# Will this change to a Trainium2 kernel pass its check?

The kernel runs 3 model parts in a row (eva02, sana, gemma270) on the 8 cores of one Trainium2 chip. It is written with Tile and Bass and kept as a source tree under src/, which a build step joins into one file. The check builds it, runs it in the instruction-level simulator with the race detector on, and compares the outputs with a reference. The source before the change passes.

## The change

~~~diff
--- a/src/common/arena.py
+++ b/src/common/arena.py
@@ -1,7 +1,7 @@
 from concourse import mybir
 F32, BF16 = mybir.dt.float32, mybir.dt.bfloat16
 SLOT, SLOTS = 7168, 14
-SIZES = {"consts": 5120, "rows": 5120, "cache": 34816, "land": 19200, "work": 48128, "ring": SLOTS * SLOT}
+SIZES = {"consts": 5696, "rows": 5120, "cache": 34816, "land": 19200, "work": 47552, "ring": SLOTS * SLOT}
 REGIONS, TOTAL = {}, 0
 for _name, _size in SIZES.items():
     REGIONS[_name] = (TOTAL, _size)
--- a/src/common/env.py
+++ b/src/common/env.py
@@ -10,13 +10,14 @@
         self.tc, self.arena, self.ins, self.nc = tc, arena, ins, tc.nc
         self.lanes, self.stream, self.consts = Lanes(tc), Stream(tc, arena), Consts(tc, arena)
         e, s, g = (lambda n: ins["eva02_" + n]), (lambda n: ins["sana_" + n]), (lambda n: ins["gemma270_" + n])
-        self.vec_a = Vectors(tc, arena, "vec_a", 1856, [("e_" + n, e(n)) for n in ("g_a", "b_a", "g_m", "b_m", "g_hid", "b_hid", "b_q", "b_k", "b_v")]
+        self.vec_n = Vectors(tc, arena, "vec_n", 3392, [("e_" + n, e(n)) for n in ("g_a", "b_a")])
+        self.vec_a = Vectors(tc, arena, "vec_a", 1856, [("e_" + n, e(n)) for n in ("g_m", "b_m", "g_hid", "b_hid", "b_q", "b_k", "b_v")]
                              + [("g_" + n, g(n)) for n in ("g_a", "g_a2", "g_m", "g_m2", "g_qn", "g_kn")] + [("g_" + n, g(n)[0, :]) for n in ("cos", "sin")])
         self.vec_b = Vectors(tc, arena, "vec_b", 2624, [("s_" + n, s(n)) for n in ("g_a", "b_a", "g_m", "b_m", "b_q", "b_mup")])
         self.rows = RowBias(tc, arena, "rows", "rows", 0, 2496, [
             ("e_b_down", 0, 0, e("b_down")), ("s_b_mdown", 0, 1344, s("b_mdown")), ("e_b_up", 32, 0, e("b_up")), ("s_b_v", 32, 1344, s("b_v")),
             ("e_b_o", 64, 0, e("b_o")), ("s_b_o", 64, 1344, s("b_o")), ("e_b_gate", 96, 0, e("b_gate")), ("s_b_k", 96, 1344, s("b_k"))])
-        self.sems, self.norms = {}, {n: scratch(arena, n, 3392 + 256 * i) for i, n in enumerate(NORMS)}
+        self.sems, self.norms = {}, {n: scratch(arena, n, 4160 + 256 * i) for i, n in enumerate(NORMS)}
     def sem(self, name):
         if name not in self.sems:
             self.sems[name] = self.tc.alloc_semaphore(name)
--- a/src/common/stream.py
+++ b/src/common/stream.py
@@ -8,9 +8,15 @@
         self.filled = [tc.alloc_semaphore(f"filled{i}") for i in range(SLOTS)]
         self.level = [0] * SLOTS
         self.slots = [arena.place(f"slot{i}", [128, SLOT // 2], BF16, "ring", i * SLOT) for i in range(SLOTS)]
+        self.fences = {}
         self.loads, self.issued, self.taken, self.credit, self.target = [], 0, 0, {}, {}
     def add(self, loads):
         self.loads += loads
+    def fence(self, name):
+        self.fences[name] = len(self.loads)
+    def lift(self, name, s, lane, count):
+        del self.fences[name]
+        self.pump(s, after=(lane, count))
     def slot(self, n):
         return self.slots[n % SLOTS]
     def view(self, n):
@@ -26,7 +32,7 @@
     def pump(self, s, upto=None, after=None):
         if after:
             self.nc.sync.wait_ge(after[0].sem, after[1])
-        while self.issued < min(upto or len(self.loads), len(self.loads)):
+        while self.issued < min([upto or len(self.loads), len(self.loads), *self.fences.values()]):
             n = self.issued
             if n >= SLOTS:
                 if n - SLOTS not in self.credit:
--- a/src/common/vectors.py
+++ b/src/common/vectors.py
@@ -11,8 +11,7 @@
         self.landed, self.total = tc.alloc_semaphore(name), 0
     def load(self, s, queue, clear):
         if clear:
-            n = s.dve.sig(self.nc.vector.memset(self.rows[:], 0.0))
-            queue.wait_ge(s.dve.sem, n)
+            queue.wait_ge(s.dve.sem, s.dve.sig(self.nc.vector.memset(self.rows[:], 0.0)))
         s.uses(self.rows)
         for key, vec in self.entries:
             at, full = self.col[key], vec.shape[0] // 128
@@ -24,7 +23,7 @@
                 self.total += 16
     def transpose(self, s, ident, ready, bank):
         s.pe.wait_dma(self.landed, self.total)
-        s.pe.wait(s.dve, ready)
+        s.pe.wait(s.dve, max(ready, s.dve.n))
         ps = self.arena.bank16(bank)[:, 0:self.n]
         n = s.pe.sig(self.nc.tensor.transpose(ps, self.rows[0:self.n, :], ident[0:self.n, 0:self.n]))
         s.dve.wait(s.pe, n)
--- a/src/eva02/attention.py
+++ b/src/eva02/attention.py
@@ -8,9 +8,10 @@
     warm = lambda bank, n: spin(env.nc, s, env.arena, bank, env.consts.ident, t["raw"][:, K, 0:512], n, [])
     for u in ((K, 0), (K, 1), (Q, 0)):
         pr.matmuls(u, range(4))
-    for u in ((K, 0), (K, 1), (Q, 0)):
-        pr.finish(u, range(4, 8))
+    pr.finish((K, 0), range(4, 8))
+    pr.finish((K, 1), range(4, 8))
     pr.turn((K, 0))
+    pr.finish((Q, 0), range(4, 8))
     pr.turn((K, 1))
     env.stream.pump(s, 14, after=(s.pe, pr.last))
     pr.matmuls((V, 0), range(4))
@@ -41,22 +42,17 @@
     mx.read[3] = [pr.read["val", 0]]
     s.pe.wait(*pr.turned[Q, 1])
     mx.prepare(0)
+    rows = mx.rows(0, 6)
     mix.open(0, mx.read[0] + mx.read[1])
     warm(7, 3)
-    rows = mx.rows(0, 6)
-    warm(7, 4)
     s.pe.wait(*pr.read["val", 1])
     def between(r):
         mx.unit(4 + r // 2, r % 2, 3)
-        if r < 2:
-            warm(4, 2)
     end = mix.chunk(0, 2, rows, between)
     mx.prepare(1)
-    s.pe.wait(*mix.s_read[0][0])
-    warm(0, 4)
+    rows = mx.rows(1, 6)
     mix.open(1, [])
-    rows = mx.rows(1, 6)
-    warm(7, 4)
+    warm(7, 3)
     mix.divide(0, 2, end, on_act=False)
     end = mix.chunk(1, 3, rows, between=lambda r: warm(7, 2) if r < 2 else None)
     for i in range(2):
--- a/src/eva02/hidden.py
+++ b/src/eva02/hidden.py
@@ -1,5 +1,6 @@
 from src.common.ops import ADD, FN, MULT, SUB
 from src.common.turn import Turner
+from src.common.warm import spin
 def scalars(env, s, t):
     nc, m = env.nc, (env.norms["e_h"], env.norms["e_p"])
     s.dve.sig(nc.vector.tensor_copy(t["stat_all"][:, 0], t["stat"][:]))
@@ -30,6 +31,7 @@
 def down_partner(env, s, t):
     nc, ar = env.nc, env.arena
     m, ready = scalars(env, s, t)
+    spin(nc, s, ar, 6, env.consts.ident, t["h2T"][:].rearrange("p a b -> p (a b)")[:, 0:512], 14, [])
     par = turned(env, s, t, 1, m[1], ready[1], [4, 5], [], (s.act, s.dve))
     par.pair(0)
     par.pair(1)
@@ -38,6 +40,8 @@
     for k in range(11):
         if k % 3 == 0:
             loads.append(env.stream.take(s))
+            if k == 0:
+                env.stream.lift("stats", s, s.pe, s.pe.n)
         if k % 2 == 0 and k // 2 + 2 < 6:
             par.pair(k // 2 + 2)
         elif k % 2:
@@ -52,7 +56,7 @@
     s.hold(s.act, s.act.sig(nc.scalar.copy(t["part_out"][:, 0:512], ar.bank(0))), t["part_out"], ar.pairs[0])
     s.dve.wait(s.pe, last[1])
     s.hold(s.dve, s.dve.sig(nc.vector.tensor_copy(t["part_out"][:, 512:1024], ar.bank(1))), t["part_out"], ar.pairs[0])
-    s.uses(t["hid"], t["hidT"], env.consts.half, env.vec_a.cols, *ar.pairs[2:])
+    s.uses(t["h2T"], t["hid"], t["hidT"], env.consts.half, env.vec_a.cols, *ar.pairs[2:])
     return loads
 def down_own(env, s, t, loads):
     last = {}
--- a/src/eva02/mlp_in.py
+++ b/src/eva02/mlp_in.py
@@ -28,9 +28,9 @@
     nc, ar, xh, v, pair = env.nc, env.arena, t["xh"], env.vec_a, env.arena.pairs[0]
     q = [norm.apply(xh[:, i * 256:i * 256 + 256], pair[:, i * 256:i * 256 + 256]) for i in range(4)]
     tiles = [(xh[:, k * 128:k * 128 + 128], q[k // 2], v("e_g_m", k), v("e_b_m", k), t["h2T"][:, k, :]) for k in range(8)]
-    got = Turner(nc, s, ar, env.consts.ident, tiles, [2, 3], lanes=(s.act, s.dve)).all()
-    for x in got[-1], got[-3]:
-        s.hold(*x, t["h2T"], ar.pairs[1])
+    got = Turner(nc, s, ar, env.consts.ident, tiles, [2, 3, 6, 7], lanes=(s.act, s.dve)).all()
+    for i, x in enumerate(got[1::2]):
+        s.hold(*x, t["h2T"], ar.pairs[(1, 1, 3, 3)[i]])
     s.act.wait(*q[3])
     a = s.act.sig(nc.scalar.copy(t["x2"][:], pair[:, :]))
     s.hold(s.act, a, pair, t["x2"])
--- a/src/eva02/own_norm.py
+++ b/src/eva02/own_norm.py
@@ -3,28 +3,30 @@
 from src.common.warm import spin
 def run(env, s, t, g):
     nc, c, x, xh = env.nc, env.consts, t["x_own"], t["xh"]
+    nc.scalar.preload_act_table_set("abs_reciprocal_sqrt_and_small")
     nc.sync.dma_start(out=x[:], in_=g("x")[:, :]).then_inc(env.sem("x_own"), 16)
+    env.vec_n.load(s, nc.scalar, False)
     c.load(nc.scalar)
-    env.vec_a.load(s, nc.scalar, True)
+    for i, n in enumerate(("cos", "sin")):
+        nc.scalar.dma_start(out=t["angles"][:, i], in_=g(n)[:, :].rearrange("(t p) c -> p t c", p=128)).then_inc(env.sem("angles"), 16)
     env.stream.pump(s, 1)
-    for i, n in enumerate(("cos", "sin")):
-        nc.sync.dma_start(out=t["angles"][:, i], in_=g(n)[:, :].rearrange("(t p) c -> p t c", p=128)).then_inc(env.sem("angles"), 16)
-    env.vec_b.load(s, nc.scalar, True)
-    env.rows.load(nc.scalar)
-    nc.scalar.preload_act_table_set("abs_reciprocal_sqrt_and_small")
+    env.vec_a.load(s, nc.sync, True)
+    env.vec_b.load(s, nc.sync, True)
+    env.rows.load(nc.sync)
     ready = c.make(s)
     norm = RowNorm(env, s, "e_a", 1e-6)
     s.dve.wait_dma(env.sem("x_own"), 16)
     norm.chunk(x[:, 0:512])
     norm.chunk(x[:, 512:1024])
     norm.finish()
-    v = env.vec_a
+    v = env.vec_n
     v.transpose(s, c.ident, ready, 7)
     s.act.wait(s.dve, v.ready)
     s.dve.wait(s.dve, v.ready)
+    before = [(s.dve, s.dve.n)]
     quarters = [norm.apply(xh[:, i * 256:i * 256 + 256], x[:, i * 256:i * 256 + 256]) for i in range(4)]
     tiles = [(xh[:, k * 128:k * 128 + 128], quarters[k // 2], v("e_g_a", k), v("e_b_a", k), (t["hT_a"], t["hT_b"])[k // 4][:, k % 4, :]) for k in range(8)]
-    got = Turner(nc, s, env.arena, c.ident, tiles, [0, 1, 2, 3], lanes=(s.act, s.dve)).all()
+    got = Turner(nc, s, env.arena, c.ident, tiles, [0, 1, 2, 3], before, lanes=(s.act, s.dve)).all()
     for k in (1, 3, 5, 7):
         s.hold(*got[k], (t["hT_a"], t["hT_b"])[k // 4])
     s.uses(x, xh, t["angles"], env.rows.tile, *(env.arena.pairs[i] for i in (0, 1, 3)))
@@ -35,7 +37,8 @@
     for i in range(2):
         for h in range(2):
             n = s.pool.sig(nc.gpsimd.tensor_copy(ex[:, i, :, h], t["angles"][:, i].unsqueeze(3).to_broadcast([128, 8, 32, 2])))
-    spin(nc, s, ar, 6, c.ident, c.half[:].rearrange("p a b -> p (a b)"), 8, [])
+    spin(nc, s, ar, 6, c.ident, c.half[:].rearrange("p a b -> p (a b)"), 10, [])
+    env.vec_a.transpose(s, c.ident, 0, 7)
     env.vec_b.transpose(s, c.ident, 0, 7)
     s.pe.wait(s.pool, n)
     for i in range(2):
@@ -45,6 +48,6 @@
         s.act.wait(s.pe, p)
         a = s.act.sig(nc.scalar.copy(t["trig"][:, i], ar.bank16(4 + i)))
     nc.scalar.preload_act_table_set("natural_log_exp_and_others")
-    spin(nc, s, ar, 6, c.ident, t["expand"][:, 0, 0:512], 24, [])
+    spin(nc, s, ar, 6, c.ident, t["expand"][:, 0, 0:512], 30, [])
     s.uses(t["expand"], t["angles"], t["trig"], c.half, ar.pairs[2], ar.pairs[3])
 
--- a/src/eva02/plan.py
+++ b/src/eva02/plan.py
@@ -9,7 +9,7 @@
     "probs": ([128, 6, 2, 512], BF16, "work", 23552),
     "recip": ([128, 512], F32, "work", 35840),
     "x_own": ([128, 1024], BF16, "work", 39936),
-    "xh": ([128, 1024], BF16, "work", 41984),
+    "xh": ([128, 1024], BF16, "work", 37888),
     "hT_a": ([128, 4, 128], BF16, "work", 44032),
     "hT_b": ([128, 4, 128], BF16, "work", 45056),
     "x2": ([128, 1024], F32, "work", 0),
--- a/src/gemma270/mlp.py
+++ b/src/gemma270/mlp.py
@@ -1,4 +1,4 @@
-from src.common.ops import ADD, FN, MULT, X
+from src.common.ops import ADD, FN, MULT
 from src.gemma270.project import bc
 from src.gemma270.rms import rstd, scale
 def norm(env, s, t):
@@ -45,11 +45,16 @@
     return s.dve.sig(nc.vector.tensor_copy(t["part"][:], ar.bank(5)[:, 0:80]))
 def final(env, s, t):
     nc, ar, v, y = env.nc, env.arena, env.vec_a, t["y_sum"]
-    n = s.dve.sig(nc.vector.tensor_reduce(out=y[:].rearrange("p k c -> p (k c)"), in_=t["parts"][:].rearrange("p r f -> p f r"), axis=X, op=ADD))
-    s.dve.wait(s.dve, n)
-    n = s.dve.sig(nc.vector.tensor_tensor(out=t["sq"][:], in0=y[:].rearrange("p k c -> p (k c)"), in1=y[:].rearrange("p k c -> p (k c)"), op=MULT))
+    for r in range(8):
+        x = nc.tensor.matmul(ar.bank(7)[:, 0:80], env.consts.ident, t["parts"][:, r, :], start=r == 0, stop=r == 7)
+    p = s.pe.sig(x)
+    s.dve.wait(s.pe, p)
+    s.act.wait(s.pe, p)
+    s.dve.sig(nc.vector.tensor_copy(y[:].rearrange("p k c -> p (k c)"), ar.bank(7)[:, 0:80]))
+    s.act.wait(s.dve, s.dve.n)
+    n = s.act.sig(nc.scalar.activation(out=t["sq"][:], in_=ar.bank(7)[:, 0:80], func=FN.Square))
     sq = t["sq"][:].rearrange("p (k c) -> p k c", k=5)
-    r = rstd(env, s, [sq[:, k] for k in range(5)], 6, t["r_m"][:], 640, (s.dve, n))
+    r = rstd(env, s, [sq[:, k] for k in range(5)], 6, t["r_m"][:], 640, (s.act, n))
     g = v.cols[:, v.col["g_g_m2"]:v.col["g_g_m2"] + 5].unsqueeze(2)
     tmp = t["h_n"][:].rearrange("p (k c) -> p k c", k=5)
     n = scale(env, s, y[:], y[:], bc(t["r_m"][:].unsqueeze(1), [128, 5, 16]), bc(g, [128, 5, 16]), tmp, r)
--- a/src/gemma270/plan.py
+++ b/src/gemma270/plan.py
@@ -8,12 +8,12 @@
     ("p_T", [128, 2, 18, 4], BF16), ("sums", [128, 8], F32), ("mix_g", [128, 4, 2, 2], BF16), ("r_o", [128, 2], F32),
     ("y_n", [128, 10], F32), ("x2_g", [128, 5, 2], F32), ("r_m", [128, 16], F32),
     ("h_n", [128, 80], F32), ("h2_g", [128, 5, 16], BF16), ("ge", [128, 2, 16], F32), ("hid_g", [128, 2, 16], BF16),
-    ("part", [128, 80], F32), ("y_sum", [128, 5, 16], F32), ("out_T", [128, 5, 16], BF16),
+    ("part", [128, 80], BF16), ("y_sum", [128, 5, 16], F32), ("out_T", [128, 5, 16], BF16),
     ("out_g", [128, 640], BF16),
 ]
 def plan():
     out = {"KT": ([128, 2, 2, 2176], BF16, "cache", 17408), "V": ([128, 2, 17, 256], BF16, "cache", 0),
-           "x_in": ([128, 8, 10], BF16, "land", 15712), "x2_all": ([128, 8, 10], F32, "land", 15872), "parts": ([128, 8, 80], F32, "land", 16192)}
+           "x_in": ([128, 8, 10], BF16, "land", 15712), "x2_all": ([128, 8, 10], F32, "land", 15872), "parts": ([128, 8, 80], BF16, "land", 16192)}
     at = 39808
     for name, shape, dt in SMALL:
         size = 4 if dt == F32 else 2
--- a/src/gemma270/project.py
+++ b/src/gemma270/project.py
@@ -16,16 +16,16 @@
     nc, ar, h = env.nc, env.arena, t["h"]
     (a, wa), (b, wb), (c, wkv) = (env.stream.take(s) for _ in range(3))
     s.pe.wait(s.dve, ready)
-    for k in range(5):
-        v = nc.tensor.matmul(ar.bank(2)[0:2, 0:256], h[:, k, :], wkv[:, 1, k, :], start=k == 0, stop=k == 4)
-    p_v = s.pe.sig(v)
     for m in range(10):
         for k in range(5):
             w = (wa[:, k] if k < 3 else wb[:, k - 3])[:, m * 128:m * 128 + 128] if m < 8 else wkv[:, 0, k, m % 2 * 128:m % 2 * 128 + 128]
             v = nc.tensor.matmul(ar.bank(1)[:, 2 * m:2 * m + 2], w, h[:, k, :], start=k == 0, stop=k == 4)
     p = s.pe.sig(v)
+    for k in range(5):
+        v = nc.tensor.matmul(ar.bank(2)[0:2, 0:256], h[:, k, :], wkv[:, 1, k, :], start=k == 0, stop=k == 4)
+    p_v = s.pe.sig(v)
     for n in (a, b, c):
-        env.stream.give(s, n, p)
+        env.stream.give(s, n, p_v)
     s.act.wait(s.pe, p)
     q = s.act.sig(nc.scalar.activation(out=t["sq_qk"][:], in_=ar.bank(1)[:, 0:20], func=FN.Square))
     s.act.wait(s.pe, p_v)
--- a/src/sana/attend.py
+++ b/src/sana/attend.py
@@ -31,10 +31,12 @@
         cols = slice(n * 384, n * 384 + 384)
         env.rows.open(c.ones, ar.bank(5 + n)[:, 0:384], "s_b_o", cols)
         nc.tensor.matmul(ar.bank(5 + n)[:, 0:384], c.ident, t["y"][:, cols], start=False, stop=False)
-    spin(nc, s, ar, 4, c.ident, t["hT_s"][:].rearrange("p a b -> p (a b)")[:, 0:512], 4, [])
-def gather_states(env, s, t):
+    spin(nc, s, ar, 4, c.ident, t["hT_s"][:].rearrange("p a b -> p (a b)")[:, 0:512], 6, [])
+def gather_states(env, s, t, free):
     nc, ar, bd = env.nc, env.arena, t["bd"]
     ps = ar.bank(3)[:, 0:297].rearrange("p (j f) -> p j f", f=33)
+    for w in free:
+        s.pe.wait(*w)
     for r in range(8):
         v = nc.tensor.matmul(ar.bank(3)[:, 0:297], env.consts.ident, t["every"][:, r, :], start=r == 0, stop=r == 7)
     p = s.pe.sig(v)
--- a/src/sana/enter.py
+++ b/src/sana/enter.py
@@ -16,9 +16,10 @@
     s.act.wait(s.dve, a)
     c = s.act.sig(nc.scalar.copy(x[:, 1024:1152], x[:, 0:128]))
     s.hold(s.act, c, x)
+    before = [(s.act, s.act.n), (s.dve, s.dve.n)]
     q = [norm.apply(xh[:, i * 256:i * 256 + 256], x[:, i * 256:i * 256 + 256]) for i in range(4)]
     tiles = [(xh[:, k % 8 * 128:k % 8 * 128 + 128], q[k % 8 // 2], v("s_g_a", k), v("s_b_a", k), t["hT_s"][:, k, :]) for k in range(9)]
-    return Turner(nc, s, ar, env.consts.ident, tiles, [6, 7, 3], [(s.act, s.act.n), (s.dve, s.dve.n)], lanes=(s.act, s.dve)).all()
+    return Turner(nc, s, ar, env.consts.ident, tiles, [6, 7, 3], before, lanes=(s.act, s.dve)).all()
 def keys_values(env, s, t, h):
     nc, ar, c = env.nc, env.arena, env.consts
     for w in h[0:1] + h[5:6]:
--- a/src/sana/layer.py
+++ b/src/sana/layer.py
@@ -5,13 +5,14 @@
 def attention(env, s, t):
     q = attend.query(env, s, t)
     attend.open_residual(env, s, t)
-    cache.turn_keys(env, s, t, 2, [4])
+    free = cache.turn_keys(env, s, t, 2, [3, 4], lanes=(s.act, s.dve))
+    bd = attend.gather_states(env, s, t, free)
+    env.stream.lift("states", s, s.pe, s.pe.n)
     hand.prepare(env, s, t)
-    bd = attend.gather_states(env, s, t)
     mx = attend.mix(env, s, t, q, bd)
     norm = mlp.out_projection(env, s, t, mx)
-    cache.turn_keys(env, s, t, 3, [0, 1, 2], [(s.dve, s.dve.n)])
-    h2, x3 = mlp.second_norm(env, s, t, norm)
+    free = cache.turn_keys(env, s, t, 3, [0, 1, 2])
+    h2, x3 = mlp.second_norm(env, s, t, norm, free)
     for x in h2[-1], h2[-2]:
         s.hold(*x, t["h2T_s"])
     s.hold(*x3, t["x3"])
@@ -41,6 +42,7 @@
             src = env.arena.bank((6, 7, 0)[n])[:, 0:384]
             v = lane.sig(nc.scalar.copy(t["part_s"][:, cols], src) if lane is s.act else nc.vector.tensor_copy(t["part_s"][:, cols], src))
             s.hold(lane, v, t["part_s"], env.arena.pairs[3], env.arena.pairs[0])
+        nc.scalar.preload_act_table_set("abs_reciprocal_sqrt_and_small")
         s.hold(*own[11], env.arena.pairs[1], env.arena.pairs[0])
         s.hold(*par[11], env.arena.pairs[1], env.arena.pairs[2], t["hidT_s"])
         s.uses(t["h2T_s"], t["h2T_s_par"], env.vec_b.cols)
--- a/src/sana/mlp.py
+++ b/src/sana/mlp.py
@@ -15,13 +15,13 @@
     for n, _ in loads:
         env.stream.give(s, n, p)
     norm.finish()
+    spin(nc, s, ar, 0, env.consts.ident, t["mixT"][:].rearrange("p a b -> p (a b)")[:, 0:512], 4, [])
     return norm
-def second_norm(env, s, t, norm):
+def second_norm(env, s, t, norm, free):
     nc, ar, xh, v = env.nc, env.arena, t["xh_s"], env.vec_b
-    spin(nc, s, ar, 3, env.consts.ident, t["mixT"][:].rearrange("p a b -> p (a b)")[:, 0:512], 6, [(s.act, s.act.n), (s.dve, s.dve.n - 4)])
     q = [norm.apply(xh[:, n * 384:n * 384 + 384], ar.bank(5 + n)[:, 0:384]) for n in range(3)]
     tiles = [(xh[:, k * 128:k * 128 + 128], q[k // 3], v("s_g_m", k), v("s_b_m", k), t["h2T_s"][:, k, :]) for k in range(9)]
-    got = Turner(nc, s, ar, env.consts.ident, tiles, [3, 4], lanes=(s.act, s.dve)).all()
+    got = Turner(nc, s, ar, env.consts.ident, tiles, [3, 4, 0, 1, 2], free, lanes=(s.act, s.dve)).all()
     s.act.wait(*q[2])
     for n in range(3):
         a = s.act.sig(nc.scalar.copy(t["x3"][:, n * 384:n * 384 + 384], ar.bank(5 + n)[:, 0:384]))
--- a/src/schedule.py
+++ b/src/schedule.py
@@ -16,10 +16,13 @@
     st.add(gemma_loads.keys(g, 0))
     st.add(eva[10:])
     st.add(gemma_loads.keys(g, 1))
-    st.add(sana[:9])
+    st.add(sana[:5])
+    st.fence("stats")
+    st.add(sana[5:9])
     st.add(gemma_loads.keys(g, 2))
     st.add(sana[9:12])
     st.add(gemma_loads.keys(g, 3))
+    st.fence("states")
     st.add(sana[12:])
     st.add(gemma_loads.weights(g))
 def run(env, outs):
@@ -34,7 +37,7 @@
         y0.store(ex)
         sana_layer.mlp_sections(env, t, ex)
         y1.send(ex)
+        y1.store(ex)
         gemma_layer.attention_section(env, t, ex)
-        y1.store(ex)
         gemma_layer.mlp_sections(env, t, ex, outs[2])
 
~~~

## Review

The change touches the arena sizes, the vector loads, the stream fences, the norms and several layer files. src/common/stream.py should show how pump, take, give and credit work before the change, since the change adds fences there.

~~~text
$ cat -n src/common/stream.py | sed -n '1,63p'
1	from src.common.arena import BF16, SLOTS, SLOT
2	class Load:
3	    def __init__(self, shape, parts):
4	        self.shape, self.parts = shape, parts
5	class Stream:
6	    def __init__(self, tc, arena):
7	        self.nc, self.arena = tc.nc, arena
8	        self.filled = [tc.alloc_semaphore(f"filled{i}") for i in range(SLOTS)]
9	        self.level = [0] * SLOTS
10	        self.slots = [arena.place(f"slot{i}", [128, SLOT // 2], BF16, "ring", i * SLOT) for i in range(SLOTS)]
11	        self.loads, self.issued, self.taken, self.credit, self.target = [], 0, 0, {}, {}
12	    def add(self, loads):
13	        self.loads += loads
14	    def slot(self, n):
15	        return self.slots[n % SLOTS]
16	    def view(self, n):
17	        shape = self.loads[n].shape
18	        size = 1
19	        for d in shape:
20	            size *= d
21	        flat = self.slot(n)[:, 0:size]
22	        if len(shape) == 1:
23	            return flat
24	        names = " ".join("abc"[:len(shape)])
25	        return flat.rearrange(f"p ({names}) -> p {names}", **dict(zip("abc", shape)))
26	    def pump(self, s, upto=None, after=None):
27	        if after:
28	            self.nc.sync.wait_ge(after[0].sem, after[1])
29	        while self.issued < min(upto or len(self.loads), len(self.loads)):
30	            n = self.issued
31	            if n >= SLOTS:
32	                if n - SLOTS not in self.credit:
33	                    return
34	                lane, count = self.credit[n - SLOTS]
35	                if lane is not None:
36	                    self.nc.sync.wait_ge(lane.sem, count)
37	            view = self.view(n)
38	            for pick, src in self.loads[n].parts:
39	                self.nc.sync.dma_start(out=pick(view), in_=src).then_inc(self.filled[n % SLOTS], 16)
40	                self.level[n % SLOTS] += 16
41	            self.target[n] = self.level[n % SLOTS]
42	            s.uses(self.slot(n))
43	            self.issued += 1
44	    def take(self, s):
45	        n = self.taken
46	        self.taken += 1
47	        s.pe.wait_dma(self.filled[n % SLOTS], self.target[n])
48	        s.late.append((self.slot(n), lambda: n in self.credit))
49	        return n, self.view(n)
50	    def give(self, s, n, count):
51	        self.credit[n] = (s.pe, count)
52	        s.hold(s.pe, count, self.slot(n))
53	        self.pump(s)
54	    def settle(self):
55	        self.credit = {n: (None, 0) for n in self.credit}
56	def by_rows(src, k0, k1, pick=lambda v: v, cols=None, step=1):
57	    src = src[:, :] if cols is None else src[:, cols]
58	    out = []
59	    for k in range(k0, k1, step):
60	        n = min(step, k1 - k)
61	        part = src[k * 128:(k + n) * 128, :].rearrange("(k p) c -> p k c", k=n)
62	        out.append((lambda v, a=k - k0, b=k - k0 + n: pick(v)[:, a:b], part))
63	    return out
~~~

The stream file shows take reads self.target[n], so a fenced load must be issued before its take. Every non-empty line of src/common/vectors.py should show how load and transpose count.

~~~text
$ grep -rnE . src/common/vectors.py
1:from src.common.ops import BF16, F32
2:class Vectors:
3:    def __init__(self, tc, arena, name, at, entries):
4:        self.nc, self.arena, self.entries, self.col, n = tc.nc, arena, entries, {}, 0
5:        for key, vec in entries:
6:            self.col[key] = n
7:            n += -(-vec.shape[0] // 128)
8:        self.n = n
9:        self.rows = arena.place(name + "_rows", [128, 128], BF16, "consts", at + 512)
10:        self.cols = arena.place(name + "_cols", [128, 128], F32, "consts", at)
11:        self.landed, self.total = tc.alloc_semaphore(name), 0
12:    def load(self, s, queue, clear):
13:        if clear:
14:            n = s.dve.sig(self.nc.vector.memset(self.rows[:], 0.0))
15:            queue.wait_ge(s.dve.sem, n)
16:        s.uses(self.rows)
17:        for key, vec in self.entries:
18:            at, full = self.col[key], vec.shape[0] // 128
19:            if full:
20:                queue.dma_start(out=self.rows[at:at + full, :], in_=vec[0:full * 128].rearrange("(k p) -> k p", p=128)).then_inc(self.landed, 16)
21:                self.total += 16
22:            if vec.shape[0] % 128:
23:                queue.dma_start(out=self.rows[at + full:at + full + 1, 0:vec.shape[0] % 128], in_=vec[full * 128:].unsqueeze(0)).then_inc(self.landed, 16)
24:                self.total += 16
25:    def transpose(self, s, ident, ready, bank):
26:        s.pe.wait_dma(self.landed, self.total)
27:        s.pe.wait(s.dve, ready)
28:        ps = self.arena.bank16(bank)[:, 0:self.n]
29:        n = s.pe.sig(self.nc.tensor.transpose(ps, self.rows[0:self.n, :], ident[0:self.n, 0:self.n]))
30:        s.dve.wait(s.pe, n)
31:        s.uses(self.rows, self.cols)
32:        self.ready = s.dve.sig(self.nc.vector.tensor_copy(self.cols[:, 0:self.n], ps))
33:        return self.ready
34:    def __call__(self, key, k=0):
35:        return self.cols[:, self.col[key] + k:self.col[key] + k + 1]
~~~

src/eva02/attention.py in full should show what guarded banks 0, 4 and 7 and the warm spins, since the change removes several spins and one wait and moves the rows and finish lines.

~~~text
$ cat -n src/eva02/attention.py | sed -n '1,66p'
1	from src.common.warm import spin
2	from src.eva02.mixing import Mixing
3	from src.eva02.project import K, Q, V, Projections
4	from src.eva02.scores import Maxima
5	from src.gemma270 import cache
6	def run(env, s, t):
7	    pr, mx, mix = Projections(env, s, t), Maxima(env, s, t), Mixing(env, s, t)
8	    warm = lambda bank, n: spin(env.nc, s, env.arena, bank, env.consts.ident, t["raw"][:, K, 0:512], n, [])
9	    for u in ((K, 0), (K, 1), (Q, 0)):
10	        pr.matmuls(u, range(4))
11	    for u in ((K, 0), (K, 1), (Q, 0)):
12	        pr.finish(u, range(4, 8))
13	    pr.turn((K, 0))
14	    pr.turn((K, 1))
15	    env.stream.pump(s, 14, after=(s.pe, pr.last))
16	    pr.matmuls((V, 0), range(4))
17	    pr.turn((Q, 0))
18	    pr.finish((V, 0), range(4, 8))
19	    pr.matmuls((Q, 1), range(4))
20	    for u in ((K, 0), (K, 1), (Q, 0)):
21	        s.pe.wait(*pr.turned[u])
22	    mx.unit(0, 0, 0, [pr.read[K, 1]])
23	    mx.unit(0, 1, 1, [pr.read[V, 0], pr.read[Q, 0]])
24	    pr.finish((Q, 1), range(4, 8))
25	    mx.unit(1, 0, 0)
26	    pr.matmuls((V, 1), range(4))
27	    pr.turn((Q, 1), on_pool=True)
28	    mx.unit(1, 1, 1)
29	    pr.finish((V, 1), range(4, 8))
30	    env.stream.give(s, pr.load, pr.last)
31	    cache.load_values(env, s, t, s.pe, pr.last)
32	    mx.unit(2, 0, 0)
33	    pr.values(0, 6, pr.free[6])
34	    mx.unit(2, 1, 1)
35	    pr.values(1, 4, [pr.read[V, 1], pr.read[Q, 1]])
36	    s.pe.wait(*pr.free[7][0])
37	    mx.unit(3, 0, 0)
38	    warm(7, 3)
39	    mx.unit(3, 1, 1)
40	    warm(7, 4)
41	    mx.read[3] = [pr.read["val", 0]]
42	    s.pe.wait(*pr.turned[Q, 1])
43	    mx.prepare(0)
44	    mix.open(0, mx.read[0] + mx.read[1])
45	    warm(7, 3)
46	    rows = mx.rows(0, 6)
47	    warm(7, 4)
48	    s.pe.wait(*pr.read["val", 1])
49	    def between(r):
50	        mx.unit(4 + r // 2, r % 2, 3)
51	        if r < 2:
52	            warm(4, 2)
53	    end = mix.chunk(0, 2, rows, between)
54	    mx.prepare(1)
55	    s.pe.wait(*mix.s_read[0][0])
56	    warm(0, 4)
57	    mix.open(1, [])
58	    rows = mx.rows(1, 6)
59	    warm(7, 4)
60	    mix.divide(0, 2, end, on_act=False)
61	    end = mix.chunk(1, 3, rows, between=lambda r: warm(7, 2) if r < 2 else None)
62	    for i in range(2):
63	        s.hold(*mix.s_read[i][0], env.arena.pairs[i])
64	    mix.divide(1, 3, end, on_act=True)
65	    names = ("all_a", "all_b", "raw", "trig", "turn_a", "turn_b", "qk", "val", "probs", "m_row", "max_part", "max_neg", "max_t", "recip", "mix")
66	    s.uses(*(t[n] for n in names), env.consts.half, env.vec_a.cols)
~~~

src/eva02/mixing.py, whose open is reordered by the change, should show which bank each method writes and which wait precedes it.

~~~text
$ cat -n src/eva02/mixing.py | sed -n '1,73p'
1	from src.common.ops import FN, MULT
2	ROWS = [slice(0, 64), slice(64, 128)]
3	PROBS = 6
4	class Mixing:
5	    def __init__(self, env, s, t):
6	        self.s, self.t, self.nc, self.ar, self.c = s, t, env.nc, env.arena, env.consts
7	        self.n, self.s_read, self.p_read, self.rec_read = 0, [[], []], [None] * PROBS, []
8	    def open(self, ch, waits):
9	        for w in waits:
10	            self.s.pe.wait(*w)
11	        self.ahead = [self._dots(ch, r) for r in range(2)]
12	    def chunk(self, ch, out_pair, waits, between=None):
13	        for w in waits:
14	            self.s.pe.wait(*w)
15	        exps = []
16	        for r in range(9):
17	            if r < 8:
18	                exps.append(self._scores(ch, r))
19	                if between:
20	                    between(r)
21	            if r > 0:
22	                self._products(r - 1, out_pair, exps[r - 1])
23	        return self.s.pe.n
24	    def _dots(self, ch, r):
25	        k, c5 = self.n % 2, slice(ch * 512, ch * 512 + 512)
26	        self.n += 1
27	        for w in self.s_read[k]:
28	            self.s.pe.wait(*w)
29	        for h in range(2):
30	            qk = self.t["qk"]
31	            self.nc.tensor.matmul(self.ar.pairs[k][:, h * 512:h * 512 + 512], qk[ROWS[h], 1, r * 128:r * 128 + 128], qk[ROWS[h], 0, c5], start=True, stop=False)
32	        return k, (self.n - 1) % PROBS
33	    def _scores(self, ch, r):
34	        nc, s, t = self.nc, self.s, self.t
35	        k, slot = self.ahead[r] if r < 2 else self._dots(ch, r)
36	        c5 = slice(ch * 512, ch * 512 + 512)
37	        for h in range(2):
38	            one = slice(h * 64, h * 64 + 1)
39	            v = nc.tensor.matmul(self.ar.pairs[k][:, h * 512:h * 512 + 512], self.c.ones[one, :], t["m_row"][one, c5], start=False, stop=True)
40	        p = s.pe.sig(v)
41	        if self.p_read[slot]:
42	            s.act.wait(*self.p_read[slot])
43	        s.act.wait(s.pe, p)
44	        a = s.act.sig(nc.scalar.activation(out=t["probs"][:, slot].rearrange("p h c -> p (h c)"), in_=self.ar.pairs[k][:, :], func=FN.Exp, scale=0.125))
45	        self.s_read[k] = [(s.act, a)]
46	        return slot, a
47	    def _products(self, r, out_pair, exp):
48	        nc, s, t = self.nc, self.s, self.t
49	        slot, a = exp
50	        s.pe.wait(s.act, a)
51	        for b in range(2):
52	            for h in range(2):
53	                lhs = self.c.ones[:, 0:64] if b else t["val"][:, r, h * 64:h * 64 + 64]
54	                v = nc.tensor.matmul(self.ar.pairs[out_pair][ROWS[h], b * 512:b * 512 + 512], lhs, t["probs"][:, slot, h, :], start=r == 0, stop=r == 7)
55	        self.p_read[slot] = (s.pe, s.pe.sig(v))
56	    def divide(self, ch, out_pair, ready, on_act):
57	        nc, s, t, rec = self.nc, self.s, self.t, self.t["recip"]
58	        o = self.ar.pairs[out_pair]
59	        if on_act:
60	            for w in self.rec_read:
61	                s.act.wait(*w)
62	            s.act.wait(s.pe, ready)
63	            a = s.act.sig(nc.scalar.activation(out=rec[:], in_=o[:, 512:1024], func=FN.Ln))
64	            s.act.wait(s.act, a)
65	            a = s.act.sig(nc.scalar.activation(out=rec[:], in_=rec[:], func=FN.Exp, scale=-1.0))
66	            s.dve.wait(s.act, a)
67	        else:
68	            s.dve.wait(s.pe, ready)
69	            a = s.dve.sig(nc.vector.reciprocal(out=rec[:], in_=o[:, 512:1024]))
70	            s.dve.wait(s.dve, a)
71	        n = s.dve.sig(nc.vector.tensor_tensor(out=t["mix"][:, ch * 4:ch * 4 + 4, :].rearrange("p a b -> p (a b)"), in0=o[:, 0:512], in1=rec[:], op=MULT))
72	        self.rec_read = [(s.dve, n)]
73	        s.hold(s.dve, n, o)
~~~

src/eva02/scores.py should show where rows and prepare and unit are defined and on which lanes and banks they run.

~~~text
$ cat -n src/eva02/scores.py | sed -n '1,41p'
1	from src.common.ops import MAX, MULT, X
2	ROWS = [slice(0, 64), slice(64, 128)]
3	class Maxima:
4	    def __init__(self, env, s, t):
5	        self.s, self.t, self.nc, self.ar, self.c = s, t, env.nc, env.arena, env.consts
6	        self.read = {}
7	    def unit(self, i, half, pair, free=()):
8	        nc, s, qk, banks = self.nc, self.s, self.t["qk"], self.ar.pairs[pair]
9	        for w in list(free) + self.read.get(pair, []):
10	            s.pe.wait(*w)
11	        for h in range(2):
12	            r = ROWS[h]
13	            v = nc.tensor.matmul(banks[:, h * 512:h * 512 + 512], qk[r, 0, i * 128:i * 128 + 128], qk[r, 1, half * 512:half * 512 + 512], start=True, stop=True)
14	        p = s.pe.sig(v)
15	        s.dve.wait(s.pe, p)
16	        n = s.dve.sig(nc.vector.tensor_reduce(out=self.t["max_part"][:, i, half], in_=banks[:].rearrange("p (h c) -> p h c", h=2), axis=X, op=MAX))
17	        self.read[pair] = [(s.dve, n)]
18	    def prepare(self, ch):
19	        nc, s, t = self.nc, self.s, self.t
20	        i4 = slice(ch * 4, ch * 4 + 4)
21	        s.dve.wait(s.dve, s.dve.n)
22	        n = s.dve.sig(nc.vector.tensor_tensor(out=t["max_t"][:], in0=t["max_part"][:, i4, 0], in1=t["max_part"][:, i4, 1], op=MAX))
23	        s.dve.wait(s.dve, n)
24	        self.ready = s.dve.sig(nc.vector.tensor_scalar(out=t["max_neg"][:, :, i4].rearrange("p h i -> p i h"), in0=t["max_t"][:], scalar1=-1.0, scalar2=None, op0=MULT))
25	    def rows(self, ch, bank):
26	        nc, s, t = self.nc, self.s, self.t
27	        for w in self.read[bank // 2]:
28	            s.pe.wait(*w)
29	        s.pe.wait(s.dve, self.ready)
30	        ps = self.ar.bank(bank)
31	        for h in range(2):
32	            for j in range(4):
33	                v = nc.tensor.matmul(ps[h * 64:h * 64 + 1, j * 128:j * 128 + 128], t["max_neg"][:, h, ch * 4 + j:ch * 4 + j + 1], self.c.ident, start=True, stop=True)
34	        p = s.pe.sig(v)
35	        c5 = slice(ch * 512, ch * 512 + 512)
36	        s.dve.wait(s.pe, p)
37	        s.act.wait(s.pe, p)
38	        n = s.dve.sig(nc.vector.tensor_copy(t["m_row"][0:1, c5], ps[0:1, :]))
39	        a = s.act.sig(nc.scalar.copy(t["m_row"][64:65, c5], ps[64:65, :]))
40	        self.read[bank // 2] = [(s.dve, n), (s.act, a)]
41	        return self.read[bank // 2]
~~~

The lines read show _dots and rows carry their own pair waits, so the removed spins in attention lose no guard. src/common/turn.py should show which banks the turner uses.

~~~text
$ grep -rnE . src/common/turn.py
1:from src.common.ops import ADD, FN, MULT
2:class Turner:
3:    def __init__(self, nc, s, arena, ident, tiles, banks, free=(), lanes=None):
4:        self.nc, self.s, self.arena, self.ident, self.tiles, self.banks = nc, s, arena, ident, tiles, banks
5:        self.got, self.readers, self.free, self.lanes = [], {}, free, lanes or (s.dve, s.act)
6:    def pair(self, i):
7:        nc, s, bank = self.nc, self.s, self.banks[i % len(self.banks)]
8:        for w in self.readers.get(bank, self.free):
9:            s.pe.wait(*w)
10:        part = self.tiles[2 * i:2 * i + 2]
11:        for j, (src, ready, *_) in enumerate(part):
12:            s.pe.wait(*ready)
13:            p = src.shape[-1]
14:            v = nc.tensor.transpose(self.arena.bank16(bank)[0:p, j * 128:j * 128 + 128], src, self.ident)
15:        n = s.pe.sig(v)
16:        lane = self.lanes[i % len(self.lanes)]
17:        lane.wait(s.pe, n)
18:        for j, (src, ready, g, b, dst) in enumerate(part):
19:            ps = self.arena.bank16(bank)[0:src.shape[-1], j * 128:j * 128 + 128]
20:            if lane is s.act:
21:                v = nc.scalar.activation(out=dst, in_=ps, func=FN.Identity, scale=g, bias=b) if g is not None else nc.scalar.copy(dst, ps)
22:            elif g is not None:
23:                v = nc.vector.tensor_scalar(out=dst, in0=ps, scalar1=g, scalar2=b, op0=MULT, op1=ADD)
24:            else:
25:                v = nc.vector.tensor_copy(dst, ps)
26:            self.got.append((lane, lane.sig(v)))
27:        self.readers[bank] = [self.got[-1]]
28:    def all(self):
29:        for i in range(-(-len(self.tiles) // 2)):
30:            self.pair(i)
31:        return self.got
~~~

How do the sana sections order turn_keys and gather_states before the change?

~~~text
$ cat -n src/sana/layer.py | sed -n '1,64p'
1	from src.common.ops import ADD
2	from src.eva02 import hidden
3	from src.gemma270 import cache, hand
4	from src.sana import attend, enter, mlp
5	def attention(env, s, t):
6	    q = attend.query(env, s, t)
7	    attend.open_residual(env, s, t)
8	    cache.turn_keys(env, s, t, 2, [4])
9	    hand.prepare(env, s, t)
10	    bd = attend.gather_states(env, s, t)
11	    mx = attend.mix(env, s, t, q, bd)
12	    norm = mlp.out_projection(env, s, t, mx)
13	    cache.turn_keys(env, s, t, 3, [0, 1, 2], [(s.dve, s.dve.n)])
14	    h2, x3 = mlp.second_norm(env, s, t, norm)
15	    for x in h2[-1], h2[-2]:
16	        s.hold(*x, t["h2T_s"])
17	    s.hold(*x3, t["x3"])
18	    s.uses(*(t[n] for n in ("xh_s", "hT_s", "every", "qT", "bd", "mix_s", "mixT", "rden", "y")))
19	    s.uses(env.consts.half, env.vec_b.cols, env.rows.tile, *env.arena.pairs)
20	def enter_section(env, t, ex, loads):
21	    with env.lanes.section("s_enter") as s:
22	        enter.run(env, s, t, hidden.down_own(env, s, t, loads))
23	    ex.gather("states", t["every"][:], t["state"][:])
24	    env.stream.settle()
25	def attention_section(env, t, ex):
26	    with env.lanes.section("s_attention") as s:
27	        attention(env, s, t)
28	    ex.to_partner("h2_s", t["h2T_s_par"][:], t["h2T_s"][:])
29	    env.stream.settle()
30	def mlp_sections(env, t, ex):
31	    section, nc = env.lanes.section, env.nc
32	    with section("s_up") as s:
33	        nc.scalar.preload_act_table_set("gelu_apprx_tanh_and_others")
34	        up, down = [], []
35	        own = mlp.up(env, s, t, 0, t["h2T_s"], up, (0, 1, 2), [], False)
36	        par = mlp.up(env, s, t, 1, t["h2T_s_par"], up, (3, 4, 5), [], True)
37	        done = mlp.down(env, s, t, 1, down, (6, 7, 0), par, False, [own[3]])
38	        for n in range(3):
39	            cols, lane = slice(n * 384, n * 384 + 384), (s.dve, s.act, s.dve)[n]
40	            lane.wait(s.pe, done[n])
41	            src = env.arena.bank((6, 7, 0)[n])[:, 0:384]
42	            v = lane.sig(nc.scalar.copy(t["part_s"][:, cols], src) if lane is s.act else nc.vector.tensor_copy(t["part_s"][:, cols], src))
43	            s.hold(lane, v, t["part_s"], env.arena.pairs[3], env.arena.pairs[0])
44	        s.hold(*own[11], env.arena.pairs[1], env.arena.pairs[0])
45	        s.hold(*par[11], env.arena.pairs[1], env.arena.pairs[2], t["hidT_s"])
46	        s.uses(t["h2T_s"], t["h2T_s_par"], env.vec_b.cols)
47	    ex.to_partner("part_s", t["part_s_in"][:], t["part_s"][:])
48	    env.stream.settle()
49	    with section("s_down") as s:
50	        done = mlp.down(env, s, t, 0, down, (1, 2, 3), None, True, [])
51	        for n, _ in down:
52	            env.stream.give(s, n, done[2])
53	        x = s.dve.sig(nc.vector.tensor_tensor(out=t["x3"][:], in0=t["x3"][:], in1=t["part_s_in"][:], op=ADD))
54	        y = []
55	        s.dve.wait(s.dve, x)
56	        for n in range(3):
57	            cols = slice(n * 384, n * 384 + 384)
58	            s.dve.wait(s.pe, done[n])
59	            y.append((s.dve, s.dve.sig(nc.vector.tensor_tensor(out=t["y1"][:, cols], in0=t["x3"][:, cols], in1=env.arena.bank(1 + n)[:, 0:384], op=ADD))))
60	        s.hold(*y[2], t["y1"])
61	        hand.turn_last_rows(env, s, t, y[0:2], 4, [])
62	        s.uses(t["x3"], t["part_s_in"], t["hidT_s"], env.rows.tile, env.consts.half, *env.arena.pairs[0:3])
63	    ex.swap("tokens", t["x_in"][:], t["hand"][:].rearrange("p s k b -> p s (k b)"))
64	    env.stream.settle()
~~~

src/sana/attend.py should show the readers and writers of banks 3 and 4 around open_residual, gather_states and mix, since turn_keys now takes bank 3 before gather_states does.

~~~text
$ cat -n src/sana/attend.py | sed -n '1,73p'
1	from src.common.ops import ADD, FN, MAX, MULT
2	from src.common.turn import Turner
3	from src.common.warm import spin
4	def query(env, s, t):
5	    nc, ar, v = env.nc, env.arena, env.vec_b
6	    loads = [env.stream.take(s) for _ in range(3)]
7	    got = []
8	    for m in range(9):
9	        ps = ar.bank(m // 4)[:, m % 4 * 128:m % 4 * 128 + 128]
10	        for k in range(9):
11	            w = nc.tensor.matmul(ps, loads[k // 3][1][:, k % 3, m * 128:m * 128 + 128], t["hT_s"][:, k, :], start=k == 0, stop=k == 8)
12	        if m % 4 < 3 and m < 8:
13	            continue
14	        p = s.pe.sig(w)
15	        lane = (s.act, s.dve)[m // 4 % 2]
16	        lane.wait(s.pe, p)
17	        for i in range(m // 4 * 4, m + 1):
18	            src = ar.bank(m // 4)[:, i % 4 * 128:i % 4 * 128 + 128]
19	            if lane is s.act:
20	                x = nc.scalar.activation(out=t["qT"][:, i, :], in_=src, func=FN.Relu, bias=v("s_b_q", i), scale=1.0)
21	            else:
22	                x = nc.vector.tensor_scalar(out=t["qT"][:, i, :], in0=src, scalar1=v("s_b_q", i), scalar2=0.0, op0=ADD, op1=MAX)
23	            got.append((lane, lane.sig(x)))
24	    for n, _ in loads:
25	        env.stream.give(s, n, p)
26	    return got
27	def open_residual(env, s, t):
28	    nc, ar, c = env.nc, env.arena, env.consts
29	    env.rows.wait(s)
30	    for n in range(3):
31	        cols = slice(n * 384, n * 384 + 384)
32	        env.rows.open(c.ones, ar.bank(5 + n)[:, 0:384], "s_b_o", cols)
33	        nc.tensor.matmul(ar.bank(5 + n)[:, 0:384], c.ident, t["y"][:, cols], start=False, stop=False)
34	    spin(nc, s, ar, 4, c.ident, t["hT_s"][:].rearrange("p a b -> p (a b)")[:, 0:512], 4, [])
35	def gather_states(env, s, t):
36	    nc, ar, bd = env.nc, env.arena, t["bd"]
37	    ps = ar.bank(3)[:, 0:297].rearrange("p (j f) -> p j f", f=33)
38	    for r in range(8):
39	        v = nc.tensor.matmul(ar.bank(3)[:, 0:297], env.consts.ident, t["every"][:, r, :], start=r == 0, stop=r == 7)
40	    p = s.pe.sig(v)
41	    got = []
42	    for q in range(4):
43	        lane = (s.dve, s.act)[q // 2]
44	        lane.wait(s.pe, p)
45	        r = slice(q * 32, q * 32 + 32)
46	        for dst, src in ((bd[r, :, q * 32:q * 32 + 32], ps[r, :, 0:32]), (bd[r, :, 128 + q:129 + q], ps[r, :, 32:33])):
47	            n = lane.sig(nc.vector.tensor_copy(dst, src) if lane is s.dve else nc.scalar.copy(dst, src))
48	        got.append((lane, n))
49	    return got
50	def mix(env, s, t, q, bd):
51	    nc, ar = env.nc, env.arena
52	    for w in bd:
53	        s.pe.wait(*w)
54	    ready = []
55	    for b in range(3):
56	        ps = ar.bank(b)[:, 0:396].rearrange("p (j f) -> p j f", f=132)
57	        for w in (q[3], q[7], q[8])[b:b + 1]:
58	            s.pe.wait(*w)
59	        for j in range(3):
60	            s.pe.wait(*q[3 * b + j])
61	            v = nc.tensor.matmul(ps[:, j], t["qT"][:, 3 * b + j, :], t["bd"][:, 3 * b + j, :], start=True, stop=True)
62	        p = s.pe.sig(v)
63	        s.dve.wait(s.pe, p)
64	        rd = t["rden"][:, b].rearrange("p (j h) -> p j h", h=4)
65	        n = s.dve.sig(nc.vector.tensor_scalar(out=rd, in0=ps[:, :, 128:132], scalar1=1e-6, scalar2=None, op0=ADD))
66	        s.dve.wait(s.dve, n)
67	        n = s.dve.sig(nc.vector.reciprocal(out=rd, in_=rd))
68	        s.dve.wait(s.dve, n)
69	        out = t["mix_s"][:, b * 384:b * 384 + 384].rearrange("p (j h e) -> p j h e", j=3, h=4)
70	        src = ps[:, :, 0:128].rearrange("p j (h e) -> p j h e", h=4)
71	        ready.append((s.dve, s.dve.sig(nc.vector.tensor_tensor(out=out, in0=src, in1=rd.unsqueeze(3).to_broadcast([128, 3, 4, 32]), op=MULT))))
72	    tiles = [(t["mix_s"][:, k * 128:k * 128 + 128], ready[k // 3], None, None, t["mixT"][:, k, :]) for k in range(9)]
73	    return Turner(nc, s, ar, env.consts.ident, tiles, [3, 4], bd, lanes=(s.act, s.dve)).all()
~~~

src/gemma270/cache.py should show what turn_keys returns, since the change now uses its result as the list of waits called free.

~~~text
$ cat -n src/gemma270/cache.py | sed -n '1,27p'
1	from src.gemma270.loads import KEY_TILES
2	def load_values(env, s, t, lane, n):
3	    nc = env.nc
4	    nc.sync.wait_ge(lane.sem, n)
5	    for b in range(2):
6	        nc.sync.dma_start(out=t["V"][:, b], in_=env.ins["gemma270_v_past"][b, 0].rearrange("(p t) e -> p t e", p=128)).then_inc(env.sem("values"), 16)
7	    s.uses(t["V"])
8	def turn_keys(env, s, t, i, banks, free=(), lanes=None):
9	    nc, ar = env.nc, env.arena
10	    b, t0, t1 = KEY_TILES[i]
11	    load, w = env.stream.take(s)
12	    lanes, read, n = lanes or (s.act,), {}, 0
13	    for j in range(2):
14	        for a in range(t0, t1, 4):
15	            z, bank, lane = min(a + 4, t1), banks[n % len(banks)], lanes[n % len(lanes)]
16	            for x in read.get(bank, free):
17	                s.pe.wait(*x)
18	            for k in range(a, z):
19	                v = nc.tensor.transpose(ar.bank16(bank)[:, (k - a) * 128:(k - a) * 128 + 128], w[:, k - t0, j * 128:j * 128 + 128], env.consts.ident)
20	            p = s.pe.sig(v)
21	            lane.wait(s.pe, p)
22	            dst, src = t["KT"][:, b, j, a * 128:z * 128], ar.bank16(bank)[:, 0:(z - a) * 128]
23	            read[bank] = [(lane, lane.sig(nc.scalar.copy(dst, src) if lane is s.act else nc.vector.tensor_copy(dst, src)))]
24	            n += 1
25	    env.stream.give(s, load, p)
26	    s.uses(t["KT"])
27	    return [x for r in read.values() for x in r]
~~~

src/sana/mlp.py should show how out_projection and second_norm guard banks 0 to 4, because second_norm now turns through five banks with the waits called free.

~~~text
$ cat -n src/sana/mlp.py | sed -n '1,68p'
1	from src.common.norm import RowNorm
2	from src.common.ops import ADD, FN
3	from src.common.turn import Turner
4	from src.common.warm import spin
5	def out_projection(env, s, t, mx):
6	    nc, ar = env.nc, env.arena
7	    norm = RowNorm(env, s, "s_m", 1e-5)
8	    loads = [env.stream.take(s) for _ in range(3)]
9	    for n in range(3):
10	        for k in range(9):
11	            s.pe.wait(*mx[k])
12	            v = nc.tensor.matmul(ar.bank(5 + n)[:, 0:384], t["mixT"][:, k, :], loads[k // 3][1][:, k % 3, n * 384:n * 384 + 384], start=False, stop=k == 8)
13	        p = s.pe.sig(v)
14	        norm.chunk(ar.bank(5 + n)[:, 0:384], (s.pe, p))
15	    for n, _ in loads:
16	        env.stream.give(s, n, p)
17	    norm.finish()
18	    return norm
19	def second_norm(env, s, t, norm):
20	    nc, ar, xh, v = env.nc, env.arena, t["xh_s"], env.vec_b
21	    spin(nc, s, ar, 3, env.consts.ident, t["mixT"][:].rearrange("p a b -> p (a b)")[:, 0:512], 6, [(s.act, s.act.n), (s.dve, s.dve.n - 4)])
22	    q = [norm.apply(xh[:, n * 384:n * 384 + 384], ar.bank(5 + n)[:, 0:384]) for n in range(3)]
23	    tiles = [(xh[:, k * 128:k * 128 + 128], q[k // 3], v("s_g_m", k), v("s_b_m", k), t["h2T_s"][:, k, :]) for k in range(9)]
24	    got = Turner(nc, s, ar, env.consts.ident, tiles, [3, 4], lanes=(s.act, s.dve)).all()
25	    s.act.wait(*q[2])
26	    for n in range(3):
27	        a = s.act.sig(nc.scalar.copy(t["x3"][:, n * 384:n * 384 + 384], ar.bank(5 + n)[:, 0:384]))
28	    return got, (s.act, a)
29	def up(env, s, t, tile, src, loads, banks, free, give):
30	    nc, ar, v, got, width = env.nc, env.arena, env.vec_b, [], lambda m: 128 if m < 11 else 32
31	    for w in free:
32	        s.pe.wait(*w)
33	    for k in range(9):
34	        if k % 2 == 0 and len(loads) < 5:
35	            loads.append(env.stream.take(s))
36	        w = loads[k // 2][1][:, k % 2]
37	        for m in list(range(8)) + ([11, 8, 9, 10] if k == 8 else [8, 9, 10, 11]):
38	            p = width(m)
39	            ps = ar.bank(banks[m // 4])[0:p, m % 4 * 128:m % 4 * 128 + 128]
40	            x = nc.tensor.matmul(ps, w[:, m * 128:m * 128 + p], src[:, k, :], start=k == 0 and m % 4 == 0, stop=k == 8 and m in (3, 7, 10))
41	        n = s.pe.sig(x)
42	        if give and (k % 2 or k == 8):
43	            env.stream.give(s, loads[k // 2][0], n)
44	    s.act.wait(s.pe, n)
45	    for m in range(12):
46	        p = width(m)
47	        ps = ar.bank(banks[m // 4])[0:p, m % 4 * 128:m % 4 * 128 + 128]
48	        a = s.act.sig(nc.scalar.activation(out=t["hidT_s"][0:p, tile, m, :], in_=ps, func=FN.Gelu_apprx_tanh, bias=v("s_b_mup", m)[0:p], scale=1.0))
49	        got.append((s.act, a))
50	    return got
51	def down(env, s, t, tile, loads, banks, hid, bias, free):
52	    nc, ar, done = env.nc, env.arena, {}
53	    for w in free:
54	        s.pe.wait(*w)
55	    for n in range(3):
56	        if bias:
57	            env.rows.open(env.consts.ones, ar.bank(banks[n])[:, 0:384], "s_b_mdown", slice(n * 384, n * 384 + 384))
58	    for k in range(12):
59	        if k % 3 == 0 and len(loads) < 4:
60	            loads.append(env.stream.take(s))
61	        if hid:
62	            s.pe.wait(*hid[k])
63	        p = 128 if k < 11 else 32
64	        for n in range(3):
65	            x = nc.tensor.matmul(ar.bank(banks[n])[:, 0:384], t["hidT_s"][0:p, tile, k, :], loads[k // 3][1][0:p, k % 3, n * 384:n * 384 + 384], start=not bias and k == 0, stop=k == 11)
66	            if k == 11:
67	                done[n] = s.pe.sig(x)
68	    return done
~~~

Lines read show mix waits ready[k//3] before bank 3 reuse, out_projection waits each mx[k], and the lifts wait on a PE count. src/gemma270/mlp.py should show who writes and reads part and parts, and which banks rstd and final use, since the reduction moves to matmuls on bank 7.

~~~text
$ cat -n src/gemma270/mlp.py | sed -n '1,63p'
1	from src.common.ops import ADD, FN, MULT, X
2	from src.gemma270.project import bc
3	from src.gemma270.rms import rstd, scale
4	def norm(env, s, t):
5	    nc, v, x = env.nc, env.vec_a, t["x2_all"]
6	    n = s.dve.sig(nc.vector.tensor_tensor(out=t["sq"][:], in0=x[:].rearrange("p r f -> p (r f)"), in1=x[:].rearrange("p r f -> p (r f)"), op=MULT))
7	    sq = t["sq"][:].rearrange("p (r k b) -> p k r b", r=8, k=5)
8	    r = rstd(env, s, [sq[:, k] for k in range(5)], 2, t["r_m"][:], 640, (s.dve, n))
9	    nc.scalar.preload_act_table_set("gelu_apprx_tanh_and_others")
10	    g = v.cols[:, v.col["g_g_m"]:v.col["g_g_m"] + 5]
11	    rb, xs = t["r_m"][:].rearrange("p (r b) -> p r b", b=2), x[:].rearrange("p r (k b) -> p k r b", k=5)
12	    s.dve.wait(*r)
13	    out = t["h2_g"][:].rearrange("p k (r b) -> p k r b", b=2)
14	    tmp = t["h_n"][:].rearrange("p (k r b) -> p k r b", k=5, b=2)
15	    n = s.dve.sig(nc.vector.tensor_tensor(out=tmp, in0=xs, in1=bc(rb.unsqueeze(1), [128, 5, 8, 2]), op=MULT))
16	    s.dve.wait(s.dve, n)
17	    return s.dve.sig(nc.vector.tensor_tensor(out=t["h2_g"][:], in0=t["h_n"][:].rearrange("p (k c) -> p k c", k=5), in1=bc(g.unsqueeze(2), [128, 5, 16]), op=MULT))
18	def gate_up(env, s, t, ready):
19	    nc, ar = env.nc, env.arena
20	    load, w = env.stream.take(s)
21	    s.pe.wait(s.dve, ready)
22	    done = []
23	    for i in range(2):
24	        for m in range(2):
25	            for k in range(5):
26	                v = nc.tensor.matmul(ar.bank(3 + i)[:, m * 16:m * 16 + 16], w[:, i, k, m * 128:m * 128 + 128], t["h2_g"][:, k, :], start=k == 0, stop=k == 4)
27	        done.append(s.pe.sig(v))
28	    env.stream.give(s, load, done[1])
29	    s.act.wait(s.pe, done[0])
30	    a = s.act.sig(nc.scalar.activation(out=t["ge"][:].rearrange("p m c -> p (m c)"), in_=ar.bank(3)[:, 0:32], func=FN.Gelu_apprx_tanh))
31	    nc.scalar.preload_act_table_set("abs_reciprocal_sqrt_and_small")
32	    s.dve.wait(s.pe, done[1])
33	    s.dve.wait(s.act, a)
34	    return s.dve.sig(nc.vector.tensor_tensor(out=t["hid_g"][:].rearrange("p m c -> p (m c)"), in0=ar.bank(4)[:, 0:32], in1=t["ge"][:].rearrange("p m c -> p (m c)"), op=MULT))
35	def down(env, s, t, ready):
36	    nc, ar = env.nc, env.arena
37	    load, w = env.stream.take(s)
38	    s.pe.wait(s.dve, ready)
39	    for m in range(5):
40	        for k in range(2):
41	            v = nc.tensor.matmul(ar.bank(5)[:, m * 16:m * 16 + 16], w[:, k, m * 128:m * 128 + 128], t["hid_g"][:, k, :], start=k == 0, stop=k == 1)
42	    p = s.pe.sig(v)
43	    env.stream.give(s, load, p)
44	    s.dve.wait(s.pe, p)
45	    return s.dve.sig(nc.vector.tensor_copy(t["part"][:], ar.bank(5)[:, 0:80]))
46	def final(env, s, t):
47	    nc, ar, v, y = env.nc, env.arena, env.vec_a, t["y_sum"]
48	    n = s.dve.sig(nc.vector.tensor_reduce(out=y[:].rearrange("p k c -> p (k c)"), in_=t["parts"][:].rearrange("p r f -> p f r"), axis=X, op=ADD))
49	    s.dve.wait(s.dve, n)
50	    n = s.dve.sig(nc.vector.tensor_tensor(out=t["sq"][:], in0=y[:].rearrange("p k c -> p (k c)"), in1=y[:].rearrange("p k c -> p (k c)"), op=MULT))
51	    sq = t["sq"][:].rearrange("p (k c) -> p k c", k=5)
52	    r = rstd(env, s, [sq[:, k] for k in range(5)], 6, t["r_m"][:], 640, (s.dve, n))
53	    g = v.cols[:, v.col["g_g_m2"]:v.col["g_g_m2"] + 5].unsqueeze(2)
54	    tmp = t["h_n"][:].rearrange("p (k c) -> p k c", k=5)
55	    n = scale(env, s, y[:], y[:], bc(t["r_m"][:].unsqueeze(1), [128, 5, 16]), bc(g, [128, 5, 16]), tmp, r)
56	    s.dve.wait(s.dve, n)
57	    out, xs = t["out_T"][:].rearrange("p k (r b) -> p k r b", b=2), t["x2_all"][:].rearrange("p r (k b) -> p k r b", k=5)
58	    n = s.dve.sig(nc.vector.tensor_tensor(out=out, in0=y[:].rearrange("p k (r b) -> p k r b", b=2), in1=xs, op=ADD))
59	    s.pe.wait(s.dve, n)
60	    for k in range(5):
61	        x = nc.tensor.transpose(ar.bank16(7)[0:16, k * 128:k * 128 + 128], t["out_T"][:, k, :], env.consts.ident)
62	    s.dve.wait(s.pe, s.pe.sig(x))
63	    s.dve.sig(nc.vector.tensor_copy(t["out_g"][0:16, :], ar.bank16(7)[0:16, 0:640]))
~~~

src/gemma270/rms.py should show which lanes rstd waits on, because final now passes an ACT count.

~~~text
$ cat -n src/gemma270/rms.py | sed -n '1,16p'
1	from src.common.ops import FN, MULT
2	def rstd(env, s, squares, bank, out, width, ready):
3	    nc = env.nc
4	    s.pe.wait(*ready)
5	    n = out.shape[-1]
6	    ps = env.arena.bank(bank)[:, 0:n]
7	    for i, sq in enumerate(squares):
8	        v = nc.tensor.matmul(ps, env.consts.ones, sq, start=i == 0, stop=i == len(squares) - 1)
9	    s.act.wait(s.pe, s.pe.sig(v))
10	    return s.act, s.act.sig(nc.scalar.activation(out=out, in_=ps, func=FN.Abs_reciprocal_sqrt, scale=1.0 / width, bias=env.consts.eps[1e-6]))
11	def scale(env, s, out, src, rb, gb, tmp, ready):
12	    nc = env.nc
13	    s.dve.wait(*ready)
14	    n = s.dve.sig(nc.vector.tensor_tensor(out=tmp, in0=src, in1=rb, op=MULT))
15	    s.dve.wait(s.dve, n)
16	    return s.dve.sig(nc.vector.tensor_tensor(out=out, in0=tmp, in1=gb, op=MULT))
~~~

The fit of BF16 partials to the tolerance stays open. Does the check on the changed kernel pass?

## Verdict

1. Memory: xh starts at 37888, where recip (35840 + 2048) ends. hT_b ends at 46080, below 47552.
2. Vectors: vec_a and vec_b share bank 7 in e_tables; max(ready, s.dve.n) makes PE wait for the first copy. Landed totals guard the DMAs.
3. Fences: both lifts precede the fenced takes. Sync waits for a PE count behind earlier slot matmuls, and credits still bound refills.
4. Attention: rows waits for read[3], _dots for s_read; the removed spins and the one removed wait guarded nothing else.
5. Sana: gather_states waits for the readers of banks 3 and 4. The lost DVE wait before turn_keys(3) is covered by ready[2] in mix. mx covers banks 3 and 4 in second_norm, free covers 0 to 2.
6. Gemma: p_v follows p, so the gives cover both. In final ACT waits for the DVE copy, and rstd passes that order on to scale. gemma270/layer.py was not opened.
7. Weightiest open risk: BF16 partials rounding; summed in PSUM and normalised, likely within tolerance. Tile's own section ordering was not read.

Forecast: passes.

## The check

~~~text
tile_stack_eva02_sana_gemma270.py: 42 modules, 1644 lines
Relative error of output 0 in the simulator: 4.787e-03
Relative error of output 1 in the simulator: 4.311e-03
Relative error of output 2 in the simulator: 5.671e-03
1 passed
~~~

## What the pass rests on

The run passed with relative errors up to 5.671e-03, so the BF16 partials fit the tolerance. In e_tables vec_a and vec_b now use bank 7 back to back. Does the kernel still pass when the wait between them is taken away?

In the e_tables section, vec_a.transpose and vec_b.transpose both run with ready 0 on bank 7. The term s.dve.n in Vectors.transpose makes PE wait until the DVE tensor_copy from bank 7 into vec_a.cols has finished before PE writes the transpose of vec_b there. With ready alone, Lane.wait drops the count 0, and the wait on vec_b's landed total orders PE behind DMA writes, not behind that DVE copy. The PE write and the DVE read of bank 7 are then unordered, and the race detector should report a data race.

~~~diff
--- a/src/common/vectors.py
+++ b/src/common/vectors.py
@@ -23,7 +23,7 @@
                 self.total += 16
     def transpose(self, s, ident, ready, bank):
         s.pe.wait_dma(self.landed, self.total)
-        s.pe.wait(s.dve, max(ready, s.dve.n))
+        s.pe.wait(s.dve, ready)
         ps = self.arena.bank16(bank)[:, 0:self.n]
         n = s.pe.sig(self.nc.tensor.transpose(ps, self.rows[0:self.n, :], ident[0:self.n, 0:self.n]))
         s.dve.wait(s.pe, n)
~~~

Data race: the race detector should raise RaceCondition in e_tables, between the PE transpose of vec_b into bank 7 and the DVE copy of that bank into vec_a.cols, both in src/common/vectors.py.

~~~text
tile_stack_eva02_sana_gemma270.py: 42 modules, 1644 lines
E   concourse.bass_interp.WorkerRaceCondition: Worker process crashed during simulation: 1 (exit code 1), 2 (exit code 1), 3 (exit code 1), 4 (exit code 1), 5 (exit code 1), 6 (exit code 1), 7 (exit code 1), 8 (exit code 1)
E   Worker 1 raised bass_rust.PsumBankConflict: PSUM bank conflict (core 0): PE WRITE(pair3) and the earlier DVE READ(pair3) both use PSUM bank 7, partitions 0-31, and nothing orders them: the earlier instruction is DVE instruction #19 and engine PE is only synchronized with DVE instructions through #18. Two engines may not access one 2048-byte PSUM bank within the same 32-partition quadrant at the same time, reads included and whether or not their bytes overlap (here partitions 0-127 on DVE and 0-127 on PE): the bank is one single-ported RAM per partition and the hardware does not arbitrate. On trn2 the NEFF runs to completion and NRT reports TRAINIUM_NC_ERROR_TYPE_PSUM_COLLISION (NRT_EXEC_COMPLETED_WITH_ERR, code 1004), a colliding read can return corrupted data and a colliding Activation or DVE write is mostly dropped; measured for every pairing of a PE write, an Activation read or write and a DVE read or write in one block, clean across quadrants and across banks. Order the two with a semaphore wait, or put them on different banks. (neuron-cc's scheduler fences such pairs, in a p
E   Prior Instruction I-357 : DVE TensorCopy wait:S[pe0]>=5 out=[dt.float32@timed_kernel/vec_a_cols_114_set:[[128, 128], [1, 67]]] in=[dt.bfloat16@pair3_set+1024:[[2048, 128], [1, 67]]]  update:S[dve1]++1 layer=timed_kernel
E   Current Instruction I-359 :  PE Matmult wait:S[vec_b]>=112 out=[dt.bfloat16@pair3_set+1024:[[2048, 128], [1, 57]]] in=[dt.bfloat16@timed_kernel/tables_b_109_set:[[384, 57], [1, 57]], dt.bfloat16@timed_kernel/vec_b_rows_115_set:[[128, 57], [1, 128]]] start_tensor_calc=True stop_tensor_calc=True is_transpose=True tile_size=(64, 128) tile_position=(0, 0)  update:S[pe1]++1 layer=timed_kernel
E   Prior READ AP: PhysicalAccessPattern(ap=[[2048, 128], [1, 67]], offset=1024, dtype=dt.bfloat16, dynamic_ap_info=None, memref='pair3', memsetref='pair3_set', shape_register=None, bass_ap=None)
E   Current WRITE AP: PhysicalAccessPattern(ap=[[2048, 128], [1, 57]], offset=1024, dtype=dt.bfloat16, dynamic_ap_info=None, memref='pair3', memsetref='pair3_set', shape_register=None, bass_ap=None)
E   Prior Instruction Traceback:
E     File "test_sim_stack_eva02_sana_gemma270.py", line 1161, in test_tile_stack_eva02_sana_gemma270
E       _rtest()
E     File "test_sim_stack_eva02_sana_gemma270.py", line 867, in test_tile_stack_eva02_sana_gemma270
E       _ret = tile_stack_eva02_sana_gemma270_kernel(tc, ins, outs)
E     File "src/main.py:17, in tile_stack_eva02_sana_gemma270_kernel
E       schedule__run(common_env__Env(tc, common_arena__Arena(tc.nc, ctx), ins), outs)
E     File "src/schedule.py:34, in schedule__run
E       sana_layer__enter_section(env, t, ex, eva02_layer__run(env, t, ex))
E     File "src/eva02/layer.py:10, in eva02_layer__run
E       eva02_own_norm__tables(env, s, t)
E     File "src/eva02/own_norm.py:41, in eva02_own_norm__tables
E       env.vec_a.transpose(s, c.ident, 0, 7)
E     File "src/common/vectors.py:31, in transpose
E       self.ready = s.dve.sig(self.nc.vector.tensor_copy(self.cols[:, 0:self.n], ps))
E   Current Instruction Traceback:
E     File "test_sim_stack_eva02_sana_gemma270.py", line 1161, in test_tile_stack_eva02_sana_gemma270
E       _rtest()
E     File "test_sim_stack_eva02_sana_gemma270.py", line 867, in test_tile_stack_eva02_sana_gemma270
E       _ret = tile_stack_eva02_sana_gemma270_kernel(tc, ins, outs)
E     File "src/main.py:17, in tile_stack_eva02_sana_gemma270_kernel
E       schedule__run(common_env__Env(tc, common_arena__Arena(tc.nc, ctx), ins), outs)
E     File "src/schedule.py:34, in schedule__run
E       sana_layer__enter_section(env, t, ex, eva02_layer__run(env, t, ex))
E     File "src/eva02/layer.py:10, in eva02_layer__run
E       eva02_own_norm__tables(env, s, t)
E     File "src/eva02/own_norm.py:42, in eva02_own_norm__tables
E       env.vec_b.transpose(s, c.ident, 0, 7)
E     File "src/common/vectors.py:28, in transpose
E       n = s.pe.sig(self.nc.tensor.transpose(ps, self.rows[0:self.n, :], ident[0:self.n, 0:self.n]))
E   (The other workers' errors are in this exception's `raised`, and on stderr.)
1 failed
~~~

## Why

In tables (src/eva02/own_norm.py), vec_a and then vec_b are transposed through PSUM bank 7, both with ready 0. In Vectors.transpose (src/common/vectors.py), max(ready, s.dve.n) makes PE wait for the DVE copy of bank 7 into vec_a's cols before it writes vec_b's transpose there; with that wait the check passed. With ready alone nothing ordered the PE write after that copy, and the run failed on this pair. The fences, moved tiles and other changed waits were not isolated.

The try named the right pair but forecast a data race; worker 1 raised PsumBankConflict, for two unordered engines on one bank.

Two transposes through bank 7 held with ready alone when run and tables each did one, held in tables with the wait for the DVE copy between them, and failed there without it.

Read before the verdict: src/common/stream.py:1-63, src/eva02/attention.py:1-66, src/eva02/mixing.py:1-73, src/eva02/scores.py:1-41, src/sana/layer.py:1-64, src/sana/attend.py:1-73, src/gemma270/cache.py:1-27, src/sana/mlp.py:1-68, src/gemma270/mlp.py:1-63, src/gemma270/rms.py:1-16.
